# Will this change to a Trainium2 kernel pass its check?

The kernel runs 3 model parts in a row (unet, rnnt, qwen05) on the 8 cores of one Trainium2 chip. It is written with Tile and Bass and kept as a source tree under src/, which a build step joins into one file. The check builds it, runs it in the instruction-level simulator with the race detector on, and compares the outputs with a reference. The source before the change passes.

## The change

~~~diff
--- a/src/qwen05/norm.py
+++ b/src/qwen05/norm.py
@@ -66,6 +66,11 @@
             s.finished(s.dve, done, h.cols)
     for h in p.halves:
         send(k, h)
+    sem = k.x.cc.sems[3 + 0].sem
+    with order.section(k, pool=[k.c.scratch]) as s:
+        for x in range(34, 50, 2):
+            k.nc.gpsimd.wait_ge(sem, x)
+        s.pool.up(k.nc.gpsimd.memset(k.c.scratch[:], 0.0))
 def rows_out(k, p, rows):
     k.x.gather([(cf.OUT, p.out1[t][:], rows[16 * t : 16 * t + 16, :]) for t in range(4)], "R s c -> S (R s) c")
 
~~~

## Review

The change adds a semaphore wait loop and a memset of k.c.scratch on gpsimd at the end of a function in src/qwen05/norm.py. What does the surrounding function do, and how do send and the halves fit together there?

~~~text
$ cat -n src/qwen05/norm.py | sed -n '1,80p'
1	from concourse import mybir
2	from src.common import order
3	from src.common import roots
4	from src.common import turn
5	from src.qwen05 import config as cf
6	ALU, ACTF = mybir.AluOpType, mybir.ActivationFunctionType
7	class Norm:
8	    def __init__(self, k, p, h, gain, bank):
9	        self.k, self.p, self.h, self.gain, self.bank = k, p, h, gain, bank
10	    def uses(self):
11	        k, h, psum = self.k, self.h, self.k.arena.over(self.bank)
12	        return dict(pe=[h.h, k.c.ident, *psum], act=[h.bank, h.sq, h.norm, h.h], dve=[h.bank, h.norm, h.h, self.p.cols, *psum], pool=[h.norm, k.c.neg_half])
13	    def step(self, s, step):
14	        v, h, n = self.k.nc.vector, self.h, self.h.norm
15	        if step == 0:
16	            s.act.wait(s.pe, s.pe.n)
17	            s.dve.wait(s.act, s.act.up(self.k.nc.scalar.activation(
18	                out=h.sq[h.span, :], in_=h.both, func=ACTF.Square, scale=cf.C**-0.5, accum_out=n[h.span, 0:1])))
19	            for b in range(2):
20	                s.dve.up(v.tensor_copy(n[h.rows[b], 1:2], n[h.rows[1 - b], 0:1]))
21	            s.dve.own()
22	            s.pool.wait(s.dve, s.dve.up(v.tensor_scalar(
23	                out=n[h.span, 2:3], in0=n[h.span, 0:1], scalar1=n[h.span, 1:2], scalar2=cf.EPS, op0=ALU.add, op1=ALU.add)))
24	            self.rooted = roots.inverse(self.k, s, n[h.span, 3:4], n[h.span, 2:3], h.span.start)
25	        elif step == 1:
26	            s.dve.wait(s.pool, self.rooted)
27	            s.act.wait(s.pool, self.rooted)
28	            scale = [n[rows, 3:4] for rows in h.rows]
29	            self.scaled = [(s.dve, s.dve.up(v.tensor_scalar_mul(h.h[:, 0 : cf.WIDE], h.x[0], scale[0])))]
30	            self.scaled.append((s.act, s.act.up(self.k.nc.scalar.activation(out=h.h[:, cf.WIDE :], in_=h.x[1], func=ACTF.Copy, scale=scale[1]))))
31	        elif step == 2:
32	            for line, count in self.scaled:
33	                s.pe.wait(line, count)
34	            ps = self.k.arena.banks(self.bank)
35	            s.dve.wait(s.pe, s.pe.up(turn.blocks(self.k, ps, [h.h[:, t * 128 : t * 128 + 128] for t in range(cf.KT)], cf.ROWS)))
36	            ps = turn.view(ps, 128, cf.KT * cf.ROWS).rearrange("p (k s) -> p k s", s=cf.ROWS)
37	            gain = self.p.gains[:, self.gain, :].unsqueeze(2).broadcast_to([128, cf.KT, cf.ROWS])
38	            s.finished(s.dve, s.dve.up(v.tensor_tensor(out=h.cols[:], in0=ps, in1=gain, op=ALU.mult)), h.cols)
39	    def send(self):
40	        send(self.k, self.h)
41	def send(k, h, hold=False):
42	    k.x.gather([(h.lane + cf.ROW, h.ht[:].rearrange("p r k s -> p r (k s)"), h.cols[:].rearrange("p k s -> p (k s)"))], "R p f -> S p R f", hold)
43	def first(k, p, rows, work):
44	    nc, v, n, twice = k.nc, k.nc.vector, work.w, slice(0, cf.C - cf.FIRST)
45	    psum = k.arena.over(2)
46	    pe = [rows, work.scaled, k.c.ident, *psum, *k.arena.over(cf.X)]
47	    with order.section(k, dict(pool=[n]), act=[rows, work.sq, n], pe=pe, dve=[rows, work.sq, work.scaled, n, p.cols, *psum], pool=[n, k.c.neg_half]) as s:
48	        s.act.up(nc.scalar.activation(out=work.sq[:, twice.stop :], in_=rows[:, twice.stop :], func=ACTF.Square, scale=cf.C**-0.5, accum_out=n[:, 0:1]))
49	        s.dve.up(v.scalar_tensor_tensor(out=work.sq[:, twice], in0=rows[:, twice], scalar=2.0 / cf.C, in1=rows[:, twice], op0=ALU.mult, op1=ALU.mult, accum_out=n[:, 1:2]))
50	        s.dve.wait(s.act, s.act.n)
51	        s.dve.own()
52	        s.pool.wait(s.dve, s.dve.up(v.tensor_scalar(out=n[:, 2:3], in0=n[:, 0:1], scalar1=n[:, 1:2], scalar2=cf.EPS, op0=ALU.add, op1=ALU.add)))
53	        for h in p.halves:
54	            mine = k.c.ident[0:64, 32 * h.g : 32 * h.g + 32]
55	            for b, at, part in ((0, 0, slice(0, cf.WIDE)), (1, 0, slice(cf.WIDE, cf.FIRST)), (1, cf.FIRST - cf.WIDE, twice)):
56	                out = h.x[b][:, at : at + part.stop - part.start]
57	                s.pe.up(nc.tensor.matmul(out, lhsT=mine, rhs=rows[:, part], start=at == 0, stop=True, skip_group_check=True))
58	        s.dve.wait(s.pool, roots.inverse(k, s, n[:, 3:4], n[:, 2:3]))
59	        s.pe.wait(s.dve, s.dve.up(v.tensor_scalar_mul(work.scaled[:], rows[:], n[:, 3:4])))
60	        s.dve.wait(s.pe, s.pe.up(turn.blocks(k, k.arena.banks(2), [work.scaled[:, t * 128 : t * 128 + 128] for t in range(cf.FIRST // 128)], 64)))
61	        ps = turn.view(k.arena.banks(2), 128, cf.FIRST // 2).rearrange("p (k s) -> p k s", s=64)
62	        for h in p.halves:
63	            for lo, hi in ((0, 5), (5, 7)):
64	                gain = p.gains[:, 0, lo:hi].unsqueeze(2).broadcast_to([128, hi - lo, cf.ROWS])
65	                done = s.dve.up(v.tensor_tensor(out=h.cols[:, lo:hi, :], in0=ps[:, 0 : hi - lo, 32 * h.g : 32 * h.g + 32], in1=gain, op=ALU.mult))
66	            s.finished(s.dve, done, h.cols)
67	    for h in p.halves:
68	        send(k, h)
69	def rows_out(k, p, rows):
70	    k.x.gather([(cf.OUT, p.out1[t][:], rows[16 * t : 16 * t + 16, :]) for t in range(4)], "R s c -> S (R s) c")
~~~

The added lines sit in norm.first, after the two send calls at lines 67-68; send calls k.x.gather on lane h.lane + cf.ROW. Where in src are k.x, its cc.sems, k.c.scratch and the lane constants defined and used?

~~~text
$ grep -rnE 'scratch|\.sems|\bcc\b|\blane\b|cf\.ROW\b|^ROW|cf\.OUT\b|wait_ge' src
src/qwen05/down.py:31:            self.k.x.scatter([(h.lane + cf.PART + i, h.parts[i][:], h.part[i][:])], "R (S s) c -> S (R s) c")
src/qwen05/norm.py:42:    k.x.gather([(h.lane + cf.ROW, h.ht[:].rearrange("p r k s -> p r (k s)"), h.cols[:].rearrange("p k s -> p (k s)"))], "R p f -> S p R f", hold)
src/qwen05/norm.py:70:    k.x.gather([(cf.OUT, p.out1[t][:], rows[16 * t : 16 * t + 16, :]) for t in range(4)], "R s c -> S (R s) c")
src/qwen05/config.py:5:ROWS = 32
src/qwen05/config.py:15:ROW, MIX, PART, LANES = 0, 1, 2, 4
src/qwen05/plan.py:13:        self.g, self.tiles, self.lane = g, (2 * g, 2 * g + 1), cf.LANES * g
src/qwen05/fold.py:25:                self.k.x.gather([(h.lane + (cf.ROW, cf.MIX)[i], h.slots[i][:], self.rows[16 * i : 16 * i + 16, :])], "R s c -> S (R s) c")
src/qwen05/heads.py:43:        k.x.scatter([(h.lane + cf.MIX, h.mixes[16 * t : 16 * t + 16, :, :], h.mix[t][:]) for t in (1, 0)], "R (S s) d -> S s R d")
src/common/stream.py:42:                    self.queue.wait_ge(self.gate, gate)
src/common/stream.py:47:                    self.queue.wait_ge(sem, counts[sem])
src/common/stream.py:58:                self.other.wait_ge(self.gate, self.opened + self.early)
src/common/order.py:11:            self.engine.wait_ge(other.sem, n)
src/common/consts.py:11:        self.centers, self.scratch = put("centers", [80, 80], F32), put("scratch", [1, 8], F32)
src/common/exchange.py:9:        with self.k.tc.collective(replica_groups=GROUPS, shared_outs=[t[:] for t in outs], sems=RING + LANES) as self.cc:
src/common/exchange.py:16:        self.cc.wait_inc(self.cc.sems[i % RING], count, acquire_for_writing=sources, block_collective=True)
src/common/exchange.py:26:        for lane, dst, src in moves:
src/common/exchange.py:27:            sem, into = self.cc.sems[RING + lane], lanes.setdefault(lane, [0, []])
src/common/exchange.py:28:            into[0] += self.cc.remote_dma_broadcast_einops(dst, src, remote_sem=sem, local_sem=self.cc.sems[n % RING], **pattern)
src/common/exchange.py:34:        for lane, (count, dsts) in self.last.items():
src/common/exchange.py:35:            self.cc.wait_inc(self.cc.sems[RING + lane], count, acquire=dsts, block_collective=hold)
src/common/kernel.py:21:        with order.section(self, pool=[self.c.scratch]) as s:
src/common/kernel.py:22:            self.nc.sync.wait_ge(s.pool.sem, s.pool.up(self.nc.gpsimd.memset(self.c.scratch[:], 0.0)))
src/rnnt/config.py:6:ROWS = SEQ * STEPS
~~~

Those lines show sems as RING plus LANES entries in exchange.py, and scratch as a [1, 8] tile whose other memset is in kernel.py lines 21-22. What is RING, what increments lane semaphores, and who else waits on them?

~~~text
$ cat -n src/common/exchange.py | sed -n '1,60p'
1	from contextlib import contextmanager
2	GROUPS = [list(range(8))]
3	RING, LANES = 3, 11
4	class Exchange:
5	    def __init__(self, k):
6	        self.k, self.rounds = k, []
7	    @contextmanager
8	    def open(self, outs):
9	        with self.k.tc.collective(replica_groups=GROUPS, shared_outs=[t[:] for t in outs], sems=RING + LANES) as self.cc:
10	            yield
11	            for i in range(max(0, len(self.rounds) - RING), len(self.rounds)):
12	                self.read(i)
13	    def read(self, i):
14	        sources = self.rounds[i]
15	        count = self.k.nc.gpsimd.remote_dma_broadcast_local_sem_inc * len(sources)
16	        self.cc.wait_inc(self.cc.sems[i % RING], count, acquire_for_writing=sources, block_collective=True)
17	    def gather(self, moves, pattern, hold=False):
18	        self.round(moves, hold, repeat=pattern)
19	    def scatter(self, moves, pattern):
20	        self.round(moves, rearrange=pattern)
21	    def round(self, moves, hold=False, **pattern):
22	        n, lanes = len(self.rounds), {}
23	        if n >= RING:
24	            self.read(n - RING)
25	        self.rounds.append([src for _, _, src in moves])
26	        for lane, dst, src in moves:
27	            sem, into = self.cc.sems[RING + lane], lanes.setdefault(lane, [0, []])
28	            into[0] += self.cc.remote_dma_broadcast_einops(dst, src, remote_sem=sem, local_sem=self.cc.sems[n % RING], **pattern)
29	            into[1].append(dst)
30	        self.last = lanes
31	        if hold is not None:
32	            self.arrive(hold)
33	    def arrive(self, hold):
34	        for lane, (count, dsts) in self.last.items():
35	            self.cc.wait_inc(self.cc.sems[RING + lane], count, acquire=dsts, block_collective=hold)
~~~

exchange.py sets RING to 3, so sems[3] is the remote semaphore of lane 0, waited on through cc.wait_inc. Where is norm.first called, and which code sends on lane 0 ahead of it?

~~~text
$ grep -rnE 'norm\.first|norm\.send|norm\.rows_out|\.send\(|\.gather\(|\.scatter\(|x\.open|collective\(|Exchange\(|\.arrive\(|order\.joined|\.round\(' src
src/qwen05/down.py:31:            self.k.x.scatter([(h.lane + cf.PART + i, h.parts[i][:], h.part[i][:])], "R (S s) c -> S (R s) c")
src/qwen05/norm.py:42:    k.x.gather([(h.lane + cf.ROW, h.ht[:].rearrange("p r k s -> p r (k s)"), h.cols[:].rearrange("p k s -> p (k s)"))], "R p f -> S p R f", hold)
src/qwen05/norm.py:70:    k.x.gather([(cf.OUT, p.out1[t][:], rows[16 * t : 16 * t + 16, :]) for t in range(4)], "R s c -> S (R s) c")
src/qwen05/fold.py:25:                self.k.x.gather([(h.lane + (cf.ROW, cf.MIX)[i], h.slots[i][:], self.rows[16 * i : 16 * i + 16, :])], "R s c -> S (R s) c")
src/qwen05/up.py:42:            self.norm.send()
src/qwen05/heads.py:42:            self.norm.send()
src/qwen05/heads.py:43:        k.x.scatter([(h.lane + cf.MIX, h.mixes[16 * t : 16 * t + 16, :, :], h.mix[t][:]) for t in (1, 0)], "R (S s) d -> S s R d")
src/schedule.py:45:            qwen_norm.rows_out(k, q, r.yrows)
src/schedule.py:48:            unet_layer.send(k, u)
src/schedule.py:62:    with tc.manual_schedule(), k.x.open(u.shared + q.shared):
src/schedule.py:77:        qwen_norm.first(k, q, r.yrows, r)
src/common/order.py:52:        stage.send()
src/common/exchange.py:9:        with self.k.tc.collective(replica_groups=GROUPS, shared_outs=[t[:] for t in outs], sems=RING + LANES) as self.cc:
src/common/exchange.py:18:        self.round(moves, hold, repeat=pattern)
src/common/exchange.py:20:        self.round(moves, rearrange=pattern)
src/common/exchange.py:32:            self.arrive(hold)
src/common/kernel.py:14:        self.x = exchange.Exchange(self)
src/unet/layer.py:24:    leave.send(k, p)
src/unet/leave.py:31:    k.x.gather([(cf.ROWS, p.slots[:], p.yout[:])], "R t c -> S t R c")
src/unet/heads.py:22:    k.x.scatter([(cf.MIX, p.mixes[16 * t : 16 * t + 16, :, :], p.mix[t][:]) for t in range(6)], "R (S s) d -> S s R d")
src/unet/norms.py:18:    k.x.gather([(cf.KT * x + t, out[:], p.h[x][t :: cf.KT, 0 : cf.T]) for t, out in enumerate(p.every[x])], "R p t -> S (R p) t")
src/unet/norms.py:59:    k.x.scatter([(cf.RESID, p.resid_d[:, :], p.res[:])], "R c S t -> S (R c) t")
~~~

Exchange.round adds the return value of remote_dma_broadcast_einops to the lane's count, and that value is unread. Where in tile.py are this function and wait_inc?

~~~text
$ grep -rnE 'wait_inc|remote_dma_broadcast_einops|remote_sem_inc|remote_wait_inc|expected_value|announced|cumulative' lib/concourse/tile.py
(library or docs, not printed)
~~~

In src the one collective is exchange.py line 9, and norm.first runs at schedule.py line 77 inside k.x.open of line 62. Which calls stand before and after line 77, by unet and by qwen05, in program order?

~~~text
$ cat -n src/schedule.py | sed -n '1,80p'
1	from src.common import fill
2	from src.common.kernel import Kernel
3	from src.qwen05 import config as qwen_config
4	from src.qwen05 import layer as qwen_layer
5	from src.qwen05 import load as qwen_load
6	from src.qwen05 import norm as qwen_norm
7	from src.qwen05 import plan as qwen_plan
8	from src.qwen05 import tables as qwen_tables
9	from src.rnnt import layer as rnnt_layer
10	from src.rnnt import load as rnnt_load
11	from src.rnnt import plan as rnnt_plan
12	from src.unet import layer as unet_layer
13	from src.unet import load as unet_load
14	from src.unet import plan as unet_plan
15	def run(tc, ins, outs):
16	    k = Kernel(tc, ins, outs)
17	    u, r, q = unet_plan.Plan(k), rnnt_plan.Plan(k), qwen_plan.Plan(k)
18	    w = [qwen_plan.Weights(k, i) for i in range(2)]
19	    send, beside = k.stream.send, k.stream.beside
20	    def in_unet(stage):
21	        if stage == "conv1":
22	            send(unet_load.second(k, u) + [by_sp] + rnnt_load.w_in(k, r, 1, 2))
23	            beside(values + rnnt_load.first(k, r))
24	            qwen_tables.fixed(k, q)
25	        elif stage == "norm3":
26	            rnnt_layer.prepare(k, r)
27	        elif stage == "conv2":
28	            send(rnnt_load.w_in(k, r, 2, 3))
29	            beside(qwen_load.vectors(k, q))
30	        elif stage == "heads":
31	            send(rnnt_load.w_back(k, r) + unet_load.fourth(k, u) + rnnt_load.w_in(k, r, 3, 5))
32	        elif stage == "residual":
33	            k.stream.early = 1
34	            send(rnnt_load.w_o(k, r))
35	            k.stream.early = 0
36	    def ahead():
37	        calls = rnnt_layer.ahead(k, r)
38	        qwen_tables.angles(k, q)
39	        gates.append(k.stream.opened)
40	        return calls, [r.w_back, r.state0, *k.arena.over(4)]
41	    def in_qwen(i, stage):
42	        if stage == "start":
43	            fill.run(k, k.arena.pairs[2], r.w_in, qwen_config.FILL)
44	        elif i == 0 and stage == "project b":
45	            qwen_norm.rows_out(k, q, r.yrows)
46	            send(qwen_load.up(k, w[0], 0))
47	        elif i == 0 and stage == "heads b":
48	            unet_layer.send(k, u)
49	        elif i == 0 and stage == "up a":
50	            send(qwen_load.down(k, w[0], 0) + qwen_load.projections(k, w[1], 1))
51	        elif i == 0 and stage == "up b":
52	            send(qwen_load.gate(k, w[1], 1))
53	        elif i == 1 and stage == "project a":
54	            send(qwen_load.mixed(k, w[1], 1, 0) + qwen_load.mixed(k, w[1], 1, 1))
55	        elif i == 1 and stage == "project b":
56	            send(qwen_load.up(k, w[1], 1))
57	            k.rows(1, enumerate(q.out1))
58	            k.store(0, u.slots, range(3))
59	        elif i == 1 and stage == "up a":
60	            send(qwen_load.down(k, w[1], 1))
61	            k.store(0, u.slots, range(3, 6))
62	    with tc.manual_schedule(), k.x.open(u.shared + q.shared):
63	        send(unet_load.first(k, u) + rnnt_load.w_in(k, r, 0, 1))
64	        beside(unet_load.rows(k, u)[1])
65	        by_sp, alike, values = unet_load.third(k, u)
66	        beside(alike)
67	        k.table("Silu")
68	        gates = []
69	        unet_layer.run(k, u, in_unet, ahead)
70	        send(rnnt_load.up(k, r) + rnnt_load.down(k, r), gates)
71	        k.table("Sigmoid")
72	        gates = rnnt_layer.steps(k, r, u.y, u.yrows, u.yout)
73	        send(qwen_load.mixed(k, w[0], 0, 0) + qwen_load.projections(k, w[0], 0) + qwen_load.mixed(k, w[0], 0, 1) + qwen_load.gate(k, w[0], 0), gates)
74	        k.table("Exp")
75	        qwen_tables.vectors(k, q)
76	        rnnt_layer.mlp(k, r, u.yrows)
77	        qwen_norm.first(k, q, r.yrows, r)
78	        qwen_layer.run(k, q, w, in_qwen)
79	        k.behind_sends()
80	        for h in q.halves:
~~~

The grep of tile.py pointed to lines 727-817 for wait_inc and _announced and 952-1009 for the send. How does the wait value accumulate on a slot?

~~~text
$ cat -n lib/concourse/tile.py | sed -n '727,806p'
(library or docs, not printed)
~~~

The schedule shows unet_layer.run ahead of norm.first inside one collective; wait_inc declares what a slot will gain. The grep of sends listed unet/norms.py lines 18 and 59 among the unet sends, line 18 on lanes built from cf.KT. How many rounds does line 18 issue on lane 0, and for which x and t?

~~~text
$ cat -n src/unet/norms.py | sed -n '1,62p'
1	from concourse import mybir
2	from src.common import columns
3	from src.common import fill
4	from src.common import groupnorm
5	from src.common import order
6	from src.common import turn
7	from src.unet import config as cf
8	from src.unet import conv
9	from src.unet import project
10	ACTF = mybir.ActivationFunctionType
11	BANKS = (2, 3)
12	def halves(t):
13	    return [t[:, 0 : cf.HALF], t[:, cf.HALF : cf.T]]
14	def banks(pair):
15	    return [pair[0:80, b, 0 : cf.HALF] for b in range(2)]
16	def send(k, p, n, beside=lambda: None):
17	    x = n % 2
18	    k.x.gather([(cf.KT * x + t, out[:], p.h[x][t :: cf.KT, 0 : cf.T]) for t, out in enumerate(p.every[x])], "R p t -> S (R p) t")
19	    beside()
20	    if cf.FILL[n]:
21	        fill.run(k, k.arena.pairs[2], p.zeros, cf.FILL[n])
22	def open_section(k, p, source, h, turned=()):
23	    small = [*p.norm, *k.arena.over(*BANKS), k.c.groups, k.c.centers]
24	    return order.section(k, dict(act=[h], pool=[p.w]), pe=[*small, *turned], dve=[*small, *source], pool=[p.w, k.c.neg_half], act=[p.w, *source])
25	def convolved(k, p, w, h, pair, n, out, x=None):
26	    return open_section(k, p, [pair], out, [*conv.uses(w, h, pair)["pe"], p.pend[n], *([k.c.ident, x] if x else [])])
27	def normed(k, s, p, w, h, pair, n, out, gain, bias, func, x=None):
28	    groupnorm.center(k, k.arena.banks(BANKS[0]), p.pend[n][:], start=True, stop=False)
29	    for b, done in enumerate(conv.emit(k, s, w, h, pair, x)):
30	        s.dve.wait(s.pe, done)
31	        groupnorm.stats(k, s, [banks(pair)[b]], p, b)
32	    groupnorm.run(k, s, banks(pair), out, halves(out), p, p.col[gain], p.col[bias], func, BANKS, pending=True)
33	def first(k, p):
34	    pair = k.arena.pairs[0]
35	    ps = turn.view(pair[:, 0, :], 80, cf.T)
36	    with open_section(k, p, [pair, *p.pend], p.h[0], [*p.rows, k.c.ident]) as s:
37	        groupnorm.stats(k, s, halves(ps), p)
38	        s.dve.wait(s.dve, columns.to_columns(k, s, p.cols[:], [rows[:] for rows in p.rows], BANKS[0]))
39	        s.dve.up(k.nc.vector.tensor_add(p.pend[0][:], p.col["b_c1c"], p.col["time"]))
40	        s.dve.up(k.nc.vector.tensor_copy(p.pend[1][:], p.col["b_c2c"]))
41	        s.dve.up(k.nc.vector.tensor_add(p.pend[2][:], p.col["b_c2c"], p.col["b_o"]))
42	        groupnorm.run(k, s, halves(ps), p.h[0], halves(p.h[0]), p, p.col["g_r1"], p.col["b_r1"], ACTF.Silu, BANKS)
43	    send(k, p, 0)
44	    with order.section(k, dve=[pair, p.x]) as s:
45	        s.dve.up(k.nc.vector.tensor_copy(p.x[:], ps))
46	def second(k, p, pair):
47	    with convolved(k, p, p.w1, p.every[0], pair, 0, p.h[1]) as s:
48	        normed(k, s, p, p.w1, p.every[0], pair, 0, p.h[1], "g_r2", "b_r2", ACTF.Silu)
49	    send(k, p, 1)
50	    project.zeros(k, p)
51	def third(k, p, pair, beside):
52	    with convolved(k, p, p.w2, p.every[1], pair, 1, p.h[0], p.x) as s:
53	        normed(k, s, p, p.w2, p.every[1], pair, 1, p.h[0], "g_at", "b_at", ACTF.Identity, p.x)
54	    send(k, p, 2, beside)
55	    with order.section(k, act=[pair, p.res, p.pend[2]]) as s:
56	        for b, part in enumerate(banks(pair)):
57	            out = p.res[:].rearrange("c r (n s) -> c n r s", s=16)[:, 3 * b : 3 * b + 3, :, :]
58	            s.act.up(k.nc.scalar.activation(out=out, in_=part.rearrange("c (n r s) -> c n r s", n=3, s=16), func=ACTF.Identity, bias=p.pend[2][:], scale=1.0))
59	    k.x.scatter([(cf.RESID, p.resid_d[:, :], p.res[:])], "R c S t -> S (R c) t")
~~~

Norms rounds with n = 0 and 2 use x = 0, thus lane 0, before norm.first; qwen05 ROW is 0, so lane 0 serves half 0. What are the unet lane constants?

~~~text
$ grep -rnE = src/unet/config.py
1:T = 768
2:C = 640
3:OWN = 80
4:KT = 5
5:HALF = 384
6:HEAD = 64
7:LAST = 512
8:MINE = 96
9:STEP_FILL = (1, 1)
10:FILL = (4, 4, 2)
11:RESID, MIX, ROWS = 10, 5, 9
12:SPLIT = (4, 6)
13:GAINS = ("g_r1", "b_r1", "b_c1c", "time", "g_r2", "b_r2", "b_c2c", "g_at", "b_at", "b_o")
~~~

Unet lanes are KT*x+t from 0 to 9 with KT 5, MIX 5, ROWS 9, RESID 10, so lane 0 gets just norms n = 0 and 2 before qwen05. The send at tile.py line 952 returns trigger.ins.remote_sem_inc, unread so far. The number that one broadcast adds to the remote semaphore on each core decides whether 48 is reached. Where do the libraries define remote_sem_inc?

~~~text
$ grep -rnE 'remote_sem_inc\b.*(:|->|=)|broadcast_local_sem_inc.*(:|->|=)|def remote_sem_inc|engines.*per core.*inc|increments? .*remote_sem' lib/concourse
(library or docs, not printed)
~~~

The grep pointed to mybir.pyi lines 1175 and 1192 for remote_sem_inc. What does the broadcast trigger there add per core?

~~~text
$ cat -n lib/concourse/mybir.pyi | sed -n '1140,1200p'
(library or docs, not printed)
~~~

mybir.pyi names REMOTE_SEM_INCS_PER_PEER without its value, so the step was not shown. The waits at 34 to 48 in steps of 2 may be met by increments of several peers in any order; the docs may state the rule in their own terms. Which doc lines tie a wait's value to the set of increments that may reach it, or name a race of a semaphore?

~~~text
$ grep -rnE 'SemaphoreRace|[Pp]artial.*(sem|wait|count)|wait.*[Pp]artial|(sem|count).*(any order|out of order|either (DMA|send|one))|outstanding.*semaphore|semaphore.*outstanding|two (DMAs|engines|sends).*(one|same) semaphore' docs
(library or docs, not printed)
~~~

The docs grep pointed to 05-dma-engines.md line 152, where a value below the full count does not tell which parts of a transfer landed. The increment per peer and the detector's rule for partial counts stay unread. Does the check report the waits from 34 to 48 as a semaphore race, hang on them, or accept them?

## Verdict

1. The change adds, behind both sends of norm.first (norm.py lines 67-68), gpsimd waits at 34, 36 to 48 on cc.sems[3], then a memset of k.c.scratch.
2. Semaphore: RING is 3 (exchange.py line 3), so sems[3] is lane 0. Lane 0 is used by unet norms n = 0 and 2 (norms.py lines 17-18) and, with ROW 0, by half 0, before the added code. Before, Exchange.arrive announced whole rounds through wait_inc.
3. Deadlock: three rounds precede the waits. If one round adds 16, likely two from each of eight cores, 48 is reached without a later send. The value of REMOTE_SEM_INCS_PER_PEER was not printed, so this stays open; a smaller step would hang. Placement by manual_schedule was not read either.
4. Memory: scratch is a [1, 8] tile (consts.py line 11); the grep showed its one other use, the memset in kernel.py lines 21-22, in a gpsimd section too. The added order.section declares it, so a data race is unlikely.
5. Heaviest risk: the round's increments come from several cores that nothing orders among themselves. A wait at 34 to 46 can be met by different cores' increments while the rest are still landing; 05-dma-engines.md line 152 says something alike of a single DMA, whose engines finish independently: an intermediate count does not tell which bytes have landed. The last wait at 48 needs the whole round, but does not mend the earlier ones. The detector's rule was not read; a semaphore race is likely.

Forecast: semaphore race.

## The check

~~~text
tile_stack_unet_rnnt_qwen05.py: 47 modules, 1672 lines
E   concourse.bass_interp.WorkerRaceCondition: Worker process crashed during simulation: 1 (exit code 1), 2 (exit code 1), 3 (exit code 1), 4 (exit code 1), 5 (exit code 1), 6 (exit code 1), 7 (exit code 1), 8 (exit code 1)
E   Worker 1 raised bass_rust.SemaphoreRace: core 1 (I-2150) increments semaphore 113:collective_3_88 from 34 to 36 and is ordered neither after Pool (I-2161)'s wait for it >= 34 nor after core 0 (I-2150) (incremented it to 34), which that wait counted: on hardware it may land first and be what that wait saw instead.
E   (The other workers' errors are in this exception's `raised`, and on stderr.)
1 failed
~~~

## Finding the cause

The run answered with a SemaphoreRace: core 1 raises collective_3_88 from 34 to 36, unordered with core 0's increment to 34 that Pool's wait I-2161 counted. What do the other workers report, and do any of them name a wait for 48?

~~~text
$ grep -rnE 'SemaphoreRace|>= ?4[0-9]|I-2161|I-21[67][0-9]' check.log
31:bass_rust.SemaphoreRace: core 2 (I-2150) increments semaphore 113:collective_3_88 from 34 to 36 and is ordered neither after Pool (I-2161)'s wait for it >= 34 nor after core 1 (I-2150) (incremented it to 34), which that wait counted: on hardware it may land first and be what that wait saw instead.
47:bass_rust.SemaphoreRace: core 1 (I-2150) increments semaphore 113:collective_3_88 from 34 to 36 and is ordered neither after Pool (I-2161)'s wait for it >= 34 nor after core 2 (I-2150) (incremented it to 34), which that wait counted: on hardware it may land first and be what that wait saw instead.
63:bass_rust.SemaphoreRace: core 1 (I-2150) increments semaphore 113:collective_3_88 from 34 to 36 and is ordered neither after Pool (I-2161)'s wait for it >= 34 nor after core 3 (I-2150) (incremented it to 34), which that wait counted: on hardware it may land first and be what that wait saw instead.
79:bass_rust.SemaphoreRace: core 1 (I-2150) increments semaphore 113:collective_3_88 from 34 to 36 and is ordered neither after Pool (I-2161)'s wait for it >= 34 nor after core 4 (I-2150) (incremented it to 34), which that wait counted: on hardware it may land first and be what that wait saw instead.
95:bass_rust.SemaphoreRace: core 1 (I-2150) increments semaphore 113:collective_3_88 from 34 to 36 and is ordered neither after Pool (I-2161)'s wait for it >= 34 nor after core 7 (I-2150) (incremented it to 34), which that wait counted: on hardware it may land first and be what that wait saw instead.
111:bass_rust.SemaphoreRace: core 1 (I-2150) increments semaphore 113:collective_3_88 from 34 to 36 and is ordered neither after Pool (I-2161)'s wait for it >= 34 nor after core 6 (I-2150) (incremented it to 34), which that wait counted: on hardware it may land first and be what that wait saw instead.
127:bass_rust.SemaphoreRace: core 1 (I-2150) increments semaphore 113:collective_3_88 from 34 to 36 and is ordered neither after Pool (I-2161)'s wait for it >= 34 nor after core 0 (I-2150) (incremented it to 34), which that wait counted: on hardware it may land first and be what that wait saw instead.
143:bass_rust.SemaphoreRace: core 1 (I-2150) increments semaphore 113:collective_3_88 from 34 to 36 and is ordered neither after Pool (I-2161)'s wait for it >= 34 nor after core 5 (I-2150) (incremented it to 34), which that wait counted: on hardware it may land first and be what that wait saw instead.
158:E   Worker 1 raised bass_rust.SemaphoreRace: core 1 (I-2150) increments semaphore 113:collective_3_88 from 34 to 36 and is ordered neither after Pool (I-2161)'s wait for it >= 34 nor after core 0 (I-2150) (incremented it to 34), which that wait counted: on hardware it may land first and be what that wait saw instea
~~~

The message shows the race at the first partial wait; for a wait for 48, the increments of the next lane-0 round also need to be ordered after that wait or after the increments it counts. In what order does qwen05/layer.py send after norm.first, and what is the next send on lane 0?

~~~text
$ cat -n src/qwen05/layer.py | sed -n '1,80p'
1	from src.common import fill
2	from src.common.order import Table, joined
3	from src.qwen05 import config as cf
4	from src.qwen05.down import Down
5	from src.qwen05.fold import Fold
6	from src.qwen05.heads import Heads
7	from src.qwen05.mixed import Mixed
8	from src.qwen05.norm import Norm
9	from src.qwen05.project import Project
10	from src.qwen05.up import Up
11	FIRST, LAST = slice(0, 3), slice(3, 5)
12	BANK = 2
13	def run(k, p, weights, during):
14	    a, b = p.halves
15	    during(0, "start")
16	    def warm(w, count):
17	        if count:
18	            fill.run(k, k.arena.pairs[0], w.v, count)
19	    for i, w in enumerate(weights):
20	        if i == 0:
21	            joined(k, Project(k, p, a, w), Heads(k, p, a, w, behind=True))
22	            during(i, "project a")
23	        else:
24	            warm(w, cf.WARM[0])
25	            joined(k, Project(k, p, a, w))
26	            during(i, "project a")
27	            joined(k, Fold(k, p, b), Heads(k, p, a, w, Norm(k, p, b, 2, BANK)))
28	            warm(w, cf.WARM[1])
29	        joined(k, Project(k, p, b, w))
30	        during(i, "project b")
31	        joined(k, Mixed(k, a, w), Heads(k, p, b, w, Norm(k, p, a, 2 * i + 1, BANK)))
32	        during(i, "heads b")
33	        k.table("Silu")
34	        warm(w, cf.WARM[2])
35	        joined(k, Up(k, p, a, w, FIRST))
36	        during(i, "up a")
37	        joined(k, Mixed(k, b, w), Up(k, p, a, w, LAST, Norm(k, p, b, 2 * i + 1, BANK)), Down(k, a, w))
38	        warm(w, cf.WARM[3])
39	        joined(k, Up(k, p, b, w, FIRST))
40	        during(i, "up b")
41	        joined(k, Fold(k, p, a, last=i == 1), Up(k, p, b, w, LAST, None if i else Norm(k, p, a, 2, BANK)), Table(k, "Exp"), Down(k, b, w))
42	    for t in range(2):
43	        joined(k, Fold(k, p, b, last=True, tiles=(t,)))
~~~

The message dealt with increments inside one round; the following round's order against a wait for 48 needs the senders. In qwen05/heads.py, which send leaves first after norm.first and on which lanes?

~~~text
$ cat -n src/qwen05/heads.py | sed -n '1,60p'
1	from src.common import attend
2	from src.common import order
3	from src.qwen05 import config as cf
4	class Heads(order.Stage):
5	    def __init__(self, k, p, h, w, norm=None, behind=False):
6	        self.k, self.p, self.h, self.w, self.norm, self.behind = k, p, h, w, norm, behind
7	    def items(self):
8	        p, h, out = self.p, self.h, []
9	        for n in range(4):
10	            j, t = n % 2, h.tiles[1 - n // 2]
11	            rows, own = slice(j * cf.HEAD, (j + 1) * cf.HEAD), 128 * (t % 2 + 1)
12	            keys = [(0, cf.HALF * f.g, f.k[rows, :]) for f in p.halves[: h.g]] + [(0, cf.HALF * h.g, h.k[rows, 0:own])]
13	            values = [p.halves[r // 2].v[:, r % 2, rows] for r in range(t + 1)]
14	            q = h.q[rows, t % 2 * 128 : t % 2 * 128 + 128]
15	            out.append(attend.Item(q=q, keys=keys, shape=(1, 128 * (t + 1)), masked=True, values=values, bias=p.bv[:, self.w.layer, rows], out=h.mix[t % 2][:, rows]))
16	        return out
17	    def uses(self):
18	        k, p, h = self.k, self.p, self.h
19	        psum, known = k.arena.over(0, 2, 4, 6), [x for f in p.halves[: h.g + 1] for x in (f.k, f.v)]
20	        parts = dict(pe=[h.q, self.w.v, *known, p.mask, k.c.ident, *p.p, *p.pt, *psum], act=[*psum, h.soft, *p.p, *p.pt], dve=[*psum, h.soft, *p.pt, p.bv])
21	        for line, tensors in (self.norm.uses() if self.norm else {}).items():
22	            parts[line] = parts.get(line, []) + tensors
23	        return parts
24	    def emit(self, s):
25	        k, p, h, norm = self.k, self.p, self.h, self.norm
26	        for line, n in h.ready if self.behind else ():
27	            s.pe.wait(line, n)
28	        steps = {(0, False): 1, (1, True): 2} if norm else {}
29	        if norm:
30	            norm.step(s, 0)
31	        def beside(s, step, late):
32	            if (step, late) in steps:
33	                norm.step(s, steps[step, late])
34	        scores = [k.arena.pairs[x][:, b : b + 1, :] for x in (0, 3) for b in range(2)]
35	        fill = (self.w.v[:].rearrange("p t c -> p (t c)"), *cf.STEP_FILL)
36	        done = attend.run(k, s, self.items(), p.p, p.pt, h.soft, p.mask[:], scores, (4, 5), (2, 0), 0, 3, lambda n: n > 1, fill, beside)
37	        for t in range(2):
38	            s.finished(s.dve, done[3 - 2 * t], h.mix[t])
39	    def send(self):
40	        k, h = self.k, self.h
41	        if self.norm:
42	            self.norm.send()
43	        k.x.scatter([(h.lane + cf.MIX, h.mixes[16 * t : 16 * t + 16, :, :], h.mix[t][:]) for t in (1, 0)], "R (S s) d -> S s R d")
~~~

The gather in fold.py line 25 uses lane ROW or MIX and may be the next round on lane 0. What stands around that line, and whose data does it need before it is sent?

~~~text
$ cat -n src/qwen05/fold.py | sed -n '1,40p'
1	from src.common import order
2	from src.qwen05 import config as cf
3	class Fold(order.Stage):
4	    def __init__(self, k, p, h, last=False, tiles=(0, 1)):
5	        self.k, self.p, self.h, self.last, self.tiles = k, p, h, last, tiles
6	        self.rows = h.h if 0 in tiles else h.h2
7	    def uses(self):
8	        h = self.h
9	        return dict(pe=[self.p.fold, *(h.parts[i] for i in self.tiles), h.bank]) | (dict(dve=[h.bank], act=[h.bank]) if self.last else {})
10	    def emit(self, s):
11	        k, h = self.k, self.h
12	        cols = [slice(b * cf.WIDE, (b + 1) * cf.WIDE) for b in range(2)]
13	        for i in self.tiles:
14	            for b in range(2):
15	                mm = k.nc.tensor.matmul(h.x[b], lhsT=self.p.fold[:, i, :], rhs=h.parts[i][:, cols[b]], start=False, stop=True, skip_group_check=True)
16	        s.pe.up(mm)
17	        if self.last:
18	            for b, (line, copy) in enumerate(((s.dve, k.nc.vector.tensor_copy), (s.act, k.nc.scalar.copy))):
19	                line.wait(s.pe, s.pe.n)
20	                s.finished(line, line.up(copy(self.rows[:, cols[b]], h.x[b])), self.rows)
21	    def send(self):
22	        h = self.h
23	        if self.last:
24	            for i in self.tiles:
25	                self.k.x.gather([(h.lane + (cf.ROW, cf.MIX)[i], h.slots[i][:], self.rows[16 * i : 16 * i + 16, :])], "R s c -> S (R s) c")
~~~

fold.py lines 21-25 send solely if last is set, so they are not the next lane-0 round; layer.py line 31 with Norm of half a likely is. It comes behind Mixed of half a, likely fed by the scatter of heads.py line 43, which Pool would issue behind the added waits. Does one wait for the full count of 48, without the seven partial ones at 34 to 46, pass?

The message names semaphore collective_3_88, which is cc.sems[3], lane 0. The sends of unet norms n = 0 and 2 and of half 0 in norm.first raise it. It stood at 32 before the third round; the log shows a step of 2 per core, so eight cores bring 16 and the full count is 48. The added loop over range(34, 50, 2) first makes Pool wait for 34 (I-2161). In this run core 0 brought 34 on worker 1 and core 1 brought 36, but nothing orders the cores' sends (I-2150) of one round, and core 1's increment is not ordered after that wait either, so either could be what it saw. The waits at 36 to 46 likely have the same fault; a wait for 48 needs every core's increments.

~~~diff
--- a/src/qwen05/norm.py
+++ b/src/qwen05/norm.py
@@ -68,8 +68,7 @@
         send(k, h)
     sem = k.x.cc.sems[3 + 0].sem
     with order.section(k, pool=[k.c.scratch]) as s:
-        for x in range(34, 50, 2):
-            k.nc.gpsimd.wait_ge(sem, x)
+        k.nc.gpsimd.wait_ge(sem, 48)
         s.pool.up(k.nc.gpsimd.memset(k.c.scratch[:], 0.0))
 def rows_out(k, p, rows):
     k.x.gather([(cf.OUT, p.out1[t][:], rows[16 * t : 16 * t + 16, :]) for t in range(4)], "R s c -> S (R s) c")
~~~

The check likely passes: the wait for 48 counts every increment of the three rounds, so no arrival of the third can replace another, and the next lane-0 round likely needs data that each core's Pool sends after this wait. The memset stays behind the whole round.

~~~text
tile_stack_unet_rnnt_qwen05.py: 47 modules, 1671 lines
Relative error of output 0 in the simulator: 2.669e-03
Relative error of output 1 in the simulator: 3.640e-03
Relative error of output 2 in the simulator: 4.242e-03
1 passed
~~~

## Why

In src/qwen05/norm.py the change made Pool wait on cc.sems[3], lane 0's semaphore, for 34, 36 and so on to 48, behind the sends of norm.first. The failing run raised SemaphoreRace on collective_3_88: on worker 1, core 0 raised it to 34, then core 1 to 36. Core 1's increment was ordered neither after Pool's wait for 34 nor after core 0's increment, so it could have been what that wait saw. With a single wait for 48, and the memset of k.c.scratch kept, the check passed. The reports name the wait for 34; the runs do not isolate those for 36 to 46.

In these runs a wait for part of a lane's round, whose increments came from cores unordered among themselves, failed, while counts of whole rounds, as Exchange.arrive announces them, held.

Read before the verdict: src/qwen05/norm.py:1-80, src/common/exchange.py:1-60, src/schedule.py:1-80, lib/concourse/tile.py:727-806, src/unet/norms.py:1-62, lib/concourse/mybir.pyi:1140-1200.
